# Will this change to a Trainium2 kernel pass its check?

The kernel runs 3 model parts in a row (ditxl, bertb, codegen350) on the 8 cores of one Trainium2 chip. It is written with Tile and Bass and kept as a source tree under src/, which a build step joins into one file. The check builds it, runs it in the instruction-level simulator with the race detector on, and compares the outputs with a reference. The source before the change passes.

## The change

~~~diff
--- a/src/bertb/loads.py
+++ b/src/bertb/loads.py
@@ -21,7 +21,9 @@
     for n in VECTORS:
         issue(c, AT[n], c.a[n][:], c.x[f"bertb_{KEYS[n]}"][:].partition_broadcast(MY_T))
 def late(c):
-    issue_parts(c, AT, "down", PARTS["down"], c.a["bw_down"][:], c.x["bertb_w_down"][:, :].rearrange("(k p) c -> p k c", p=128))
+    src = c.x["bertb_w_down"][:, :].rearrange("(m p r) c -> p m r c", p=128, r=4)
+    for m, n in enumerate(names("down", PARTS["down"])):
+        issue(c, AT[n], c.a["bw_down"][:, 4 * m : 4 * m + 4, :], src[:, m])
 def parts(weight):
     return [AT[n] for n in names(weight, PARTS[weight])]
 
--- a/src/bertb/mlp.py
+++ b/src/bertb/mlp.py
@@ -7,21 +7,25 @@
 from src.bertb.config import D, EPS, HM, KT, MY_T, T
 from src.bertb.loads import AT, parts
 from src.ditxl import mlp as ditxl
+from src.ditxl.loads import AT as DIT
 ALU, AF = mybir.AluOpType, mybir.ActivationFunctionType
 WIDE = 8 * MY_T
 OUT = ((6, slice(0, MY_T)), (7, slice(64, 64 + MY_T)))
+def hidden(m):
+    return slice(512 * (m // 4) + m % 4, 512 * (m // 4) + 512, 4)
 def up_pe(c):
     for i in parts("up"):
         c.pe.wait_ge(*landed(c, i))
     c.pe.wait_ge(c.s.bp_dve, 5)
     for i in range(3):
         outs = [c.a.bank(3 + i)[:, MY_T * m : MY_T * m + MY_T] for m in range(8)]
-        w = lambda m, k: c.a["bw_up"][:, k, 128 * (8 * i + m) : 128 * (8 * i + m) + 128]
+        w = lambda m, k: c.a["bw_up"][:, k, hidden(8 * i + m)]
         by_tiles(c.nc, outs, w, lambda m, k: c.a["bx1T"][:, MY_T * k : MY_T * k + MY_T], KT).then_inc(c.s.bu_pe, 1)
 def up_dve(c):
+    c.dve.wait_ge(*landed(c, DIT["bup"]))
     for i in range(3):
         c.dve.wait_ge(c.s.bu_pe, i + 1)
-        bias = c.a["cols2"][:, 8 * i : 8 * i + 8].unsqueeze(2).to_broadcast([128, 8, MY_T])
+        bias = c.a["bup_cols"][:, 8 * i : 8 * i + 8].unsqueeze(2).to_broadcast([128, 8, MY_T])
         ps = c.a.bank(3 + i)[:, 0:WIDE]
         c.dve.tensor_tensor(ps.rearrange("p (m t) -> p m t", m=8), ps.rearrange("p (m t) -> p m t", m=8), bias, ALU.add).then_inc(c.s.bu_dve, 1)
 def up_act(c):
--- a/src/codegen350/loads.py
+++ b/src/codegen350/loads.py
@@ -1,5 +1,5 @@
 from src.bertb.mlp import y_all
-from src.common.exchange import PER_SEND, PER_SHARED
+from src.common.exchange import PER_SHARED
 from src.common.stream import issue, issue_parts, names
 from src.bertb.loads import AT as EARLY, LOADS as BEFORE
 from src.codegen350.config import B, I, J, PARTS
@@ -29,12 +29,11 @@
     cache(c, "k", a["ck"], x["codegen350_k_past"])
     issue(c, AT["bd"], a["cbd"][:], x["codegen350_b_down"][:].partition_broadcast(B))
 def late(c):
-    c.sp.wait_ge(c.s.bd_pe, 1)
-    c.sp.wait_ge(c.s.rx_x3, PER_SEND)
     issue_parts(c, AT, "down", 2, c.a["cw_down"][:], c.x["codegen350_w_down"][:, :].rearrange("(k p) c -> p k c", p=128))
     for i in (0, 1):
         src = c.x["codegen350_w_o"][:, :].rearrange("(h e) c -> e h c", h=2)
         issue(c, AT[f"o{i}"], c.a["cw_o"][64 * i : 64 * i + 64, :, :], src)
+    c.sp.wait_ge(c.s.bd_pe, 1)
     cache(c, "v", c.a["cv"], c.x["codegen350_v_past"])
 def rows(c):
     c.sp.wait_ge(c.s.rx_y1, PER_SHARED)
--- a/src/common/consts.py
+++ b/src/common/consts.py
@@ -7,7 +7,7 @@
         ("rows", (128, 128), BF),
         ("cols", (128, 128), F32),
         ("mask24", (48, 24), F32), ("hsel", (48, 128), F32), ("ones_f", (128, 1), F32), ("mhalf", (128, 2), F32), ("junk", (128, 2), F32),
-        ("shift", (48, 96), BF), ("rows2", (24, 128), BF), ("cols2", (128, 24), F32),
+        ("shift", (48, 96), BF), ("bup_cols", (128, 24), BF),
     ]],
 }
 def where(g, t, pattern, base, step, op=ALU.is_equal):
--- a/src/ditxl/loads.py
+++ b/src/ditxl/loads.py
@@ -1,8 +1,8 @@
 from concourse import bass
 from src.common.stream import issue, issue_parts, names
 from src.ditxl.config import D, HALF, MY_T
-ROWS = ["b_mod", "up", "up64", "bq", "bk", "bga", "bba", "bbq", "bbk", "cg", "cb", "cup", "bup"]
-NAMES = ["x3", "cond", "cond16", "mod", "mod16", "x4", *ROWS, "x5", "x0", "x1", "x2", "wq", "wk", "wv", "mod_b", "mod16_b", "bv"]
+ROWS = ["b_mod", "up", "up64", "bq", "bk", "bga", "bba", "bbq", "bbk", "cg", "cb", "cup"]
+NAMES = ["x3", "cond", "cond16", "mod", "mod16", "x4", *ROWS, "x5", "x0", "x1", "x2", "wq", "wk", "wv", "mod_b", "mod16_b", "bv", "bup"]
 NAMES += [*names("wo", 3), "own1", "own0", "bo", "bd", *names("w_up", 3), *names("w_down", 2), "w_down64"]
 AT = {n: i for i, n in enumerate(NAMES)}
 LOADS = len(NAMES)
@@ -32,7 +32,6 @@
         ("cg", "codegen350_g_a", 87, 8), ("cb", "codegen350_b_a", 95, 8), ("cup", "codegen350_b_up", 103, 4),
     ):
         vector(name, key, at, n, 128)
-    load("bup", a["rows2"][:], x["bertb_b_up"].rearrange("(n p) -> n p", p=128))
     for i in (5, 0, 1, 2):
         tile(i)
     for n in "qkv":
@@ -40,6 +39,7 @@
     load("mod_b", a["dw_mod"][:, 2 * D :], w[0:128, 2 * D :])
     load("mod16_b", a["dw_mod16"][:, 2 * D :], w[128:144, 2 * D :])
     load("bv", a["dbv"][:], x["ditxl_b_v"][:].partition_broadcast(128))
+    load("bup", a["bup_cols"][:].rearrange("p (m r) -> p m r", r=4), x["bertb_b_up"].rearrange("(m p r) -> p m r", p=128, r=4))
     issue_parts(c, AT, "wo", 3, a["dw_o"][:], x["ditxl_w_o"][:, :].rearrange("(k p) c -> p k c", p=128))
     pid = c.sp.partition_id()
     load("own1", a["dx_own"][0:48, :], x["ditxl_x"][bass.ds(pid * 48 + HALF, 48), :])
--- a/src/ditxl/mod.py
+++ b/src/ditxl/mod.py
@@ -37,7 +37,7 @@
     for n in ROWS:
         c.pe.wait_ge(*landed(c, AT[n]))
     c.pe.wait_ge(c.s.const, 2)
-    transposes(c.nc, c.a.bank16(1)[:, 0:152], [c.a["rows"][:], c.a["rows2"][:]], c.a["id_b"]).then_inc(c.s.m_pe, 1)
+    transposes(c.nc, c.a.bank16(1)[:, 0:128], [c.a["rows"][:]], c.a["id_b"]).then_inc(c.s.m_pe, 1)
 def first_act(c):
     c.act.wait_ge(c.s.m_pe, 1)
     c.act.copy(c.a["dmod_part"][:, 0:18], c.a.bank(0)[:, 0:18]).then_inc(c.s.m_act, 1)
@@ -48,7 +48,6 @@
     cols = c.a["cols"]
     c.dve.wait_ge(c.s.m_pe, 2)
     c.dve.tensor_copy(cols[:], c.a.bank16(1)[:, 0:128])
-    c.dve.tensor_copy(c.a["cols2"][:], c.a.bank16(1)[:, 128:152])
     c.dve.drain()
     c.dve.tensor_scalar(cols[:, BERT_Q : BERT_Q + 6], cols[:, BERT_Q : BERT_Q + 6], BERT_SCALE, None, op0=ALU.mult)
     for at in (COL_MOD + 9, COL_MOD + 36):
~~~

## Review

The diff drops the rx_x3 wait in late of src/codegen350/loads.py, moves the bd_pe wait behind the down and o loads, and replaces rows2 and cols2 by bup_cols. Which lines of src/ set or wait on bd_pe and rx_x3, and which place or name cw_down, cw_o, cv, bup_cols, rows2 and cols2?

~~~text
$ grep -rnE 'bd_pe|rx_x3|cw_down|cw_o|"cv"|a\.cv|rows2|cols2|bw_down|bup_cols' src
src/ditxl/mod.py:40:    transposes(c.nc, c.a.bank16(1)[:, 0:152], [c.a["rows"][:], c.a["rows2"][:]], c.a["id_b"]).then_inc(c.s.m_pe, 1)
src/ditxl/mod.py:51:    c.dve.tensor_copy(c.a["cols2"][:], c.a.bank16(1)[:, 128:152])
src/ditxl/loads.py:35:    load("bup", a["rows2"][:], x["bertb_b_up"].rearrange("(n p) -> n p", p=128))
src/schedule.py:17:    with section(c, "bertb", late=[(c.s.rx_y, PER_SHARED, "dy_dram"), (c.s.rx_x3, PER_SEND, "bxT3_all")]):
src/common/consts.py:10:        ("shift", (48, 96), BF), ("rows2", (24, 128), BF), ("cols2", (128, 24), F32),
src/bertb/mlp.py:24:        bias = c.a["cols2"][:, 8 * i : 8 * i + 8].unsqueeze(2).to_broadcast([128, 8, MY_T])
src/bertb/mlp.py:36:    proj.two_chunks(c, lhsTs, [c.a["bw_down"][:, m, :] for m in range(HM)], OUT).then_inc(c.s.bd_pe, 1)
src/bertb/mlp.py:40:    transposes(c.nc, c.a.bank16(0)[:, 0 : KT * MY_T], ins, c.a["id_b"]).then_inc(c.s.bd_pe, 1)
src/bertb/mlp.py:43:    v.wait_ge(s.bd_pe, 1)
src/bertb/mlp.py:57:    v.wait_ge(s.bd_pe, 2)
src/bertb/mlp.py:66:    exchange.gather(c, a["bxT3_all"][:], a["bxT3"][:], s.rx_x3)
src/bertb/mlp.py:72:    c.pool.wait_ge(c.s.rx_x3, exchange.PER_SEND)
src/bertb/plan.py:9:    "r6": [[("bw_down", (128, HM, D), BF)]],
src/bertb/loads.py:24:    issue_parts(c, AT, "down", PARTS["down"], c.a["bw_down"][:], c.x["bertb_w_down"][:, :].rearrange("(k p) c -> p k c", p=128))
src/codegen350/mlp.py:37:            c.pe.matmul(c.a.bank(PARTS[n])[0:B, :], c.a["chidT"][:, m, :], c.a["cw_down"][:, m, at(n)], start=m == 0, stop=False)
src/codegen350/mlp.py:44:            last = c.pe.matmul(c.a.bank(PARTS[n])[0:B, :], c.a["cmixT"][:, h, :], c.a["cw_o"][:, h, at(n)], start=False, stop=h == 1)
src/codegen350/attn.py:83:            v = a["cv"][:, g % I, g // I, 128 * pair : 128 * pair + 128]
src/codegen350/plan.py:8:    "r5": [[("cw_up", (128, KT, 512), BF), ("cw_down", (128, HM, D), BF), ("cw_o", (128, 2, D), BF)]],
src/codegen350/plan.py:9:    "r6": [[("cv", (128, I, 2, 256), BF)]],
src/codegen350/loads.py:32:    c.sp.wait_ge(c.s.bd_pe, 1)
src/codegen350/loads.py:33:    c.sp.wait_ge(c.s.rx_x3, PER_SEND)
src/codegen350/loads.py:34:    issue_parts(c, AT, "down", 2, c.a["cw_down"][:], c.x["codegen350_w_down"][:, :].rearrange("(k p) c -> p k c", p=128))
src/codegen350/loads.py:37:        issue(c, AT[f"o{i}"], c.a["cw_o"][64 * i : 64 * i + 64, :, :], src)
src/codegen350/loads.py:38:    cache(c, "v", c.a["cv"], c.x["codegen350_v_past"])
src/codegen350/qkv.py:13:    engine.wait_ge(c.s.rx_x3, PER_SEND)
~~~

The output showed cw_up, cw_down and cw_o in r5 and cv in r6 of src/codegen350/plan.py, bw_down in r6 of src/bertb/plan.py, and one cols2 reader, src/bertb/mlp.py:24. From those two plans: which other tiles do the plan files put into the regions r0 to r9, and which code sizes or places the regions?

~~~text
$ grep -rnE '"r[0-9]+"|REGIONS|regions|\bHM\b.*=|\bKT\b.*=|PARTS *=|MY_T\b.* = ' src
src/ditxl/config.py:4:KT = D // 128
src/ditxl/config.py:7:MY_T = T // 8
src/ditxl/plan.py:4:    "r1": [[("dw_mod", (128, 6 * D), BF), ("dw_mod16", (16, 6 * D), BF)]],
src/ditxl/plan.py:5:    "r2": [[("dx", (128, 6, D), BF), ("dhT", (128, KT, T), BF)]],
src/ditxl/plan.py:6:    "r3": [[("dw_qkv", (128, KT, 3, MY_E), BF)]],
src/ditxl/plan.py:7:    "r4": [[("dw_o", (128, KT, D), BF)], [("drecv", (MY_T, 8, D), BF)]],
src/ditxl/plan.py:8:    "r5": [[("dw_up", (128, KT, HID), BF), ("dw_down", (128, 5, D), BF)]],
src/ditxl/plan.py:9:    "r6": [
src/ditxl/mod.py:9:PARTS = ((slice(0, 128), slice(0, 1)), (slice(0, 16), slice(1, 2)))
src/common/arena.py:6:SIZES = {"const": 8192, "r1": 36864, "r2": 27648, "r3": 9216, "r4": 20736, "r5": 21888, "r6": 36864, "act": 30720, "kt": 20480}
src/common/arena.py:7:REGIONS, _at = {}, FIRST
src/common/arena.py:9:    REGIONS[_name] = (_at, _bytes)
src/common/arena.py:16:                base, size = REGIONS[region]
src/bertb/config.py:4:KT = D // 128
src/bertb/config.py:5:MY_T = T // 8
src/bertb/config.py:7:HM = 3072 // 128
src/bertb/plan.py:5:    "r1": [[("bw_up", (128, KT, HM * 128), BF)]],
src/bertb/plan.py:6:    "r2": [[("bw_qkv", (128, 3, KT, D), BF)]],
src/bertb/plan.py:7:    "r3": [[("bw_o", (128, KT, D), BF)]],
src/bertb/plan.py:8:    "r4": [[("bxT3_all", (128, 8, KT * MY_T), BF)]],
src/bertb/plan.py:9:    "r6": [[("bw_down", (128, HM, D), BF)]],
src/bertb/loads.py:6:PARTS = {"up": 6, "q": 2, "k": 2, "v": 2, "o": 2, "down": 6, "next_up": 2}
src/bertb/qkv.py:55:    v.scalar_tensor_tensor(a["bqT"][:, :, 0:MY_T], tiles(a.bank(2)[:, 0 : KT * MY_T]), SCALE, columns(c, COL_Q, KT), op0=ALU.mult, op1=ALU.add).then_inc(s.bq_dve, 1)
src/codegen350/config.py:4:PARTS = 4
src/codegen350/config.py:8:KT = D // 128
src/codegen350/config.py:10:HM = 4
src/codegen350/mlp.py:10:PARTS = (2, 3)
src/codegen350/plan.py:4:    "r1": [[("ckT", (128, TURNED, 128), BF), ("crot", (128, 4, 32, 16), F32), ("cwq2", (128, 2, KT, 128), BF)]],
src/codegen350/plan.py:5:    "r2": [[("ck", (128, I, 2, 256), BF)]],
src/codegen350/plan.py:6:    "r3": [[("cw", (128, 3, KT, 128), BF), ("ccos", (128, 16), BF), ("csin", (128, 16), BF)]],
src/codegen350/plan.py:7:    "r4": [[("bxT3_stays", (128, 2304), BF), ("crows", (B, 768), BF), ("cbd", (B, D), BF)]],
src/codegen350/plan.py:8:    "r5": [[("cw_up", (128, KT, 512), BF), ("cw_down", (128, HM, D), BF), ("cw_o", (128, 2, D), BF)]],
src/codegen350/plan.py:9:    "r6": [[("cv", (128, I, 2, 256), BF)]],
src/codegen350/qkv.py:38:            last = pe.matmul(out, w, a["chT"][:, k, :], start=opens and k == 0, stop=k == KT - 1, skip_group_check=True)
~~~

The plans put dw_up and dw_down of ditxl in r5, shared with cw_up, cw_down and cw_o, and bw_down in r6, shared with cv; src/common/arena.py:6-16 sizes the regions. src/schedule.py:17 names rx_x3 in a list called late. In what order does src/schedule.py issue the sections?

~~~text
$ cat -n src/schedule.py | sed -n '1,60p'
1	from src.bertb import layer as bertb
2	from src.bertb.plan import PLAN as BERTB
3	from src.codegen350 import layer as codegen350
4	from src.codegen350.plan import PLAN as CODEGEN350
5	from src.common import consts
6	from src.common.arena import Arena
7	from src.common.exchange import PER_SEND, PER_SHARED
8	from src.common.order import Ctx, section
9	from src.ditxl import layer as ditxl
10	from src.ditxl.plan import PLAN as DITXL
11	def program(tc, ins, outs):
12	    nc = tc.nc
13	    a = Arena(nc, [consts.PLAN, DITXL, BERTB, CODEGEN350])
14	    c = Ctx(tc, a, ins)
15	    with section(c, "ditxl"):
16	        ditxl.run(c)
17	    with section(c, "bertb", late=[(c.s.rx_y, PER_SHARED, "dy_dram"), (c.s.rx_x3, PER_SEND, "bxT3_all")]):
18	        bertb.run(c)
19	    with section(c, "codegen350", late=[(c.s.rx_y1, PER_SHARED, "by_dram")]):
20	        codegen350.run(c)
21	    y, by_owner = outs[0], a.made["dy_dram"][:, :].rearrange("(r h i) d -> h r i d", r=8, h=2)
22	    with tc.If(nc.sync.partition_id() == 0):
23	        for half, lo in ((0, 384), (1, 0)):
24	            nc.sync.dma_start(out=y[lo : lo + 384, :].rearrange("(r i) d -> r i d", i=48), in_=by_owner[half])
25	        nc.sync.dma_start(out=outs[1][:, :], in_=a.made["by_dram"][:, :])
26	    nc.sync.dma_start(out=outs[2][:, :], in_=a["cy"][:])
~~~

src/schedule.py:17 gives section bertb the late pairs rx_y with dy_dram and rx_x3 with bxT3_all; that file did not show where the late loads are issued. It imports section from src.common.order. What does section do at its start and end, which engines are ordered there, and what do the late pairs do?

~~~text
$ cat -n src/common/order.py | sed -n '1,60p'
1	from contextlib import contextmanager
2	def steps(c, order, table):
3	    for step in order.split():
4	        f = table[step[0]]
5	        f(c, int(step[1:])) if step[1:] else f(c)
6	@contextmanager
7	def section(c, name, late=()):
8	    done = {}
9	    c.a.used.clear()
10	    with c.tc.tile_critical(name=name, done=done):
11	        yield
12	        for n, engine in (("pe", c.pe), ("act", c.act), ("dve", c.dve), ("pool", c.pool)):
13	            engine.drain().then_inc(getattr(c.s, f"end_{name}_{n}"), 1)
14	        late = {n: (sem, count) for sem, count, n in late}
15	        used = [t[:] for n, t in c.a.used.items() if n not in late] + [c.a.psum[:]]
16	        for n in ("pe", "act", "dve", "pool"):
17	            done[getattr(c.s, f"end_{name}_{n}"), 1] = used
18	        for n, key in late.items():
19	            done[key] = [c.a.made[n][:]]
20	class Sems:
21	    def __init__(self, tc):
22	        self.__dict__["tc"] = tc
23	    def __getattr__(self, name):
24	        self.__dict__[name] = self.tc.alloc_semaphore(f"k_{name}", fresh=name.startswith("rx"))
25	        return self.__dict__[name]
26	class Ctx:
27	    def __init__(self, tc, arena, ins):
28	        self.tc, self.nc, self.a, self.x = tc, tc.nc, arena, ins
29	        self.pe, self.act, self.dve, self.pool, self.sp = tc.nc.tensor, tc.nc.scalar, tc.nc.vector, tc.nc.gpsimd, tc.nc.sync
30	        self.s = Sems(tc)
31	        self.ring = [getattr(self.s, f"load{i}") for i in range(24)]
~~~

section wraps its body in tile_critical and, at lines 12-19, drains pe, act, dve and pool and declares the used tiles done on their end semaphores, with sp absent from that list. Which lines of src/ call late or define issue and landed, and which place the r5 and r6 tiles of dw_up, dw_down and the names that follow src/ditxl/plan.py:9?

~~~text
$ grep -rnE 'late\(|late$|loads\.|def (issue|landed|names|issue_parts|used)|make\(|dw_down|dw_up|"(dw_down64|r6|kt|act|const)"|\("d[a-z_0-9]+", \(|two_chunks' src
src/ditxl/layer.py:15:    loads.first(c)
src/ditxl/layer.py:23:    consts.make(c)
src/ditxl/mlp.py:18:        w = c.a["dw_up"][:, k, 128 * m : 128 * m + HT[m]]
src/ditxl/mlp.py:24:    warm(c, 20, c.a["dw_up"][:, 0, 0:512])
src/ditxl/mlp.py:56:            last = c.pe.matmul(c.a.bank(DOWN[q % 6])[:, 0:CHUNK], hid, c.a["dw_down"][:, m, at(ORDER[i])], start=m == 0, stop=m == 4)
src/ditxl/mlp.py:70:    c.pool.memset(c.a["dw_down"][64:128, 4, :], 0.0).then_inc(c.s.d_pool, 1)
src/ditxl/mlp.py:84:    warm(c, 4, c.a["dw_down"][:, 0, 0:512], bank=DOWN[0])
src/ditxl/mlp.py:102:    return c.a.dram("dy_dram", (T, D), BF)
src/ditxl/plan.py:4:    "r1": [[("dw_mod", (128, 6 * D), BF), ("dw_mod16", (16, 6 * D), BF)]],
src/ditxl/plan.py:5:    "r2": [[("dx", (128, 6, D), BF), ("dhT", (128, KT, T), BF)]],
src/ditxl/plan.py:6:    "r3": [[("dw_qkv", (128, KT, 3, MY_E), BF)]],
src/ditxl/plan.py:7:    "r4": [[("dw_o", (128, KT, D), BF)], [("drecv", (MY_T, 8, D), BF)]],
src/ditxl/plan.py:8:    "r5": [[("dw_up", (128, KT, HID), BF), ("dw_down", (128, 5, D), BF)]],
src/ditxl/plan.py:9:    "r6": [
src/ditxl/plan.py:10:        [("dqk", (72, 2, 2, T), BF), ("dv", (128, 6, 2, E + 1), BF), ("dpT", (128, 2, 6, T), BF), ("dp", (128, 4, T), BF)],
src/ditxl/plan.py:11:        [("dh2_all", (128, 8, KT * MY_T), BF), ("dhidT", (128, 5, T), BF), ("dsend", (128, 6, D), BF)],
src/ditxl/plan.py:13:    "kt": [[("dgap", (128, 2304), BF),
src/ditxl/plan.py:14:            ("dgate2", (MY_T, D), F32), ("dgate5", (MY_T, D), F32), ("dx1", (MY_T, D), F32)]],
src/ditxl/plan.py:15:    "act": [[
src/ditxl/plan.py:16:        ("dy", (MY_T, D), BF),
src/ditxl/plan.py:17:        ("dcond", (128, 2), BF), ("dtanh", (128, 2), F32), ("dsilu", (128, 2), BF),
src/ditxl/plan.py:18:        ("dmod_part", (128, 54), F32), ("dmod_all", (128, 8, 18), F32), ("dmod_all2", (128, 8, 36), F32), ("dmod", (128, 54), F32), ("dmod_b", (128, 54), BF),
src/ditxl/plan.py:19:        ("dst", (128, 6, 18), F32), ("dmv", (128, 6, 2), F32), ("drstd", (128, 6), F32), ("dnb", (128, 6), F32), ("dbq", (72, 2), F32),
src/ditxl/plan.py:20:        ("dnmax", (128, 12), F32), ("drinv", (MY_T, 16), F32), ("dbv", (128, MY_E), BF),
src/ditxl/plan.py:21:        ("dx_own", (MY_T, D), BF), ("dbo", (1, D), BF), ("dbd", (MY_T, D), BF),
src/ditxl/plan.py:22:        ("dxn2", (MY_T, D), BF), ("dmix", (MY_T, 8, MY_E), BF), ("dmix_all", (MY_T, 8, MY_E), BF),
src/ditxl/plan.py:24:        ("dtmp", (MY_T, CHUNK), F32),
src/ditxl/loads.py:49:    issue_parts(c, AT, "w_up", 3, a["dw_up"][:], x["ditxl_w_up"][:, :].rearrange("(k p) c -> p k c", p=128))
src/ditxl/loads.py:51:    issue_parts(c, AT, "w_down", 2, a["dw_down"][:, 0:4, :], wd[0:512, :].rearrange("(k p) c -> p k c", p=128))
src/ditxl/loads.py:52:    load("w_down64", a["dw_down"][0:64, 4, :], wd[512:576, :])
src/common/arena.py:6:SIZES = {"const": 8192, "r1": 36864, "r2": 27648, "r3": 9216, "r4": 20736, "r5": 21888, "r6": 36864, "act": 30720, "kt": 20480}
src/common/stream.py:1:def landed(c, i):
src/common/stream.py:3:def issue(c, i, out, src):
src/common/stream.py:8:def names(name, n):
src/common/stream.py:10:def issue_parts(c, at, name, n, out, src):
src/common/order.py:12:        for n, engine in (("pe", c.pe), ("act", c.act), ("dve", c.dve), ("pool", c.pool)):
src/common/order.py:16:        for n in ("pe", "act", "dve", "pool"):
src/common/consts.py:5:    "const": [[
src/common/consts.py:15:def make(c):
src/common/blocks.py:9:def accumulate(nc, out, pairs):
(56 lines in all)
~~~

src/ditxl/plan.py:8-11 puts dw_up and dw_down in r5 and dh2_all, dhidT and dsend in r6, and src/ditxl/mlp.py:56 reads dw_down on PE; the cut list did not show the callers of late. It did place issue, landed, names and issue_parts in src/common/stream.py. How do these functions number, wait on and queue the loads that the diff reorders?

~~~text
$ cat -n src/common/stream.py | sed -n '1,30p'
1	def landed(c, i):
2	    return c.ring[i % len(c.ring)], 16 * (i // len(c.ring) + 1)
3	def issue(c, i, out, src):
4	    r = len(c.ring)
5	    if i >= r:
6	        c.sp.wait_ge(c.ring[i % r], 16 * (i // r))
7	    c.sp.dma_start(out=out, in_=src).then_inc(c.ring[i % r], 16)
8	def names(name, n):
9	    return [f"{name}.{i}" for i in range(n)]
10	def issue_parts(c, at, name, n, out, src):
11	    step = out.shape[1] // n
12	    for i, part in enumerate(names(name, n)):
13	        cols = slice(step * i, step * i + step)
14	        issue(c, at[part], out[:, cols], src[:, cols])
~~~

issue makes load i wait until load i-24 has added 16 on its ring semaphore, and every load goes to sp.dma_start in program order, so sp's position counts. From the functions late in the diff: who calls late, and in which section does the sp stream reach the loads of cw_down, cw_o and cv?

~~~text
$ grep -rnE '\blate\b|loads\.|import loads|as [a-z_]*loads|\bLOADS\b|c\.sp\.|s\.bd_pe|next_up' src
src/ditxl/layer.py:5:from src.bertb import loads as bertb
src/ditxl/layer.py:6:from src.codegen350 import loads as codegen350
src/ditxl/layer.py:15:    loads.first(c)
src/ditxl/loads.py:8:LOADS = len(NAMES)
src/ditxl/loads.py:24:    c.sp.wait_ge(c.s.const, 1)
src/ditxl/loads.py:44:    pid = c.sp.partition_id()
src/schedule.py:17:    with section(c, "bertb", late=[(c.s.rx_y, PER_SHARED, "dy_dram"), (c.s.rx_x3, PER_SEND, "bxT3_all")]):
src/schedule.py:19:    with section(c, "codegen350", late=[(c.s.rx_y1, PER_SHARED, "by_dram")]):
src/common/stream.py:6:        c.sp.wait_ge(c.ring[i % r], 16 * (i // r))
src/common/stream.py:7:    c.sp.dma_start(out=out, in_=src).then_inc(c.ring[i % r], 16)
src/common/order.py:7:def section(c, name, late=()):
src/common/order.py:14:        late = {n: (sem, count) for sem, count, n in late}
src/common/order.py:15:        used = [t[:] for n, t in c.a.used.items() if n not in late] + [c.a.psum[:]]
src/common/order.py:18:        for n, key in late.items():
src/bertb/layer.py:5:from src.codegen350 import loads as codegen, prep
src/bertb/layer.py:11:    loads.vectors(c)
src/bertb/layer.py:13:    loads.late(c)
src/bertb/layer.py:15:    codegen.late(c)
src/bertb/mlp.py:36:    proj.two_chunks(c, lhsTs, [c.a["bw_down"][:, m, :] for m in range(HM)], OUT).then_inc(c.s.bd_pe, 1)
src/bertb/mlp.py:40:    transposes(c.nc, c.a.bank16(0)[:, 0 : KT * MY_T], ins, c.a["id_b"]).then_inc(c.s.bd_pe, 1)
src/bertb/mlp.py:43:    v.wait_ge(s.bd_pe, 1)
src/bertb/mlp.py:57:    v.wait_ge(s.bd_pe, 2)
src/bertb/loads.py:5:from src.ditxl.loads import LOADS as BEFORE
src/bertb/loads.py:6:PARTS = {"up": 6, "q": 2, "k": 2, "v": 2, "o": 2, "down": 6, "next_up": 2}
src/bertb/loads.py:7:NAMES = [n for w in ("up", "q", "k", "v", "o", "next_up", *VECTORS, "down") for n in (names(w, PARTS[w]) if w in PARTS else [w])]
src/bertb/loads.py:9:LOADS = BEFORE + len(NAMES)
src/bertb/loads.py:13:    c.sp.wait_ge(c.s.m_pe, 3)
src/bertb/loads.py:15:    c.sp.wait_ge(c.s.q_pe, 10)
src/bertb/loads.py:16:    c.sp.wait_ge(c.s.rx_h2c, PER_SEND)
src/bertb/loads.py:23:def late(c):
src/bertb/qkv.py:72:    c.sp.wait_ge(c.s.rx_k, exchange.PER_SEND)
src/bertb/qkv.py:73:    c.sp.wait_ge(c.s.rx_v, exchange.PER_SHARED)
src/bertb/qkv.py:74:    c.sp.dma_start(out=c.a["bv_all"][:], in_=v_all(c)[:, :].rearrange("(s p) (h e) -> p s h e", p=128, h=HEADS)).then_inc(c.s.bv_in, 16)
src/codegen350/layer.py:8:    loads.rows(c)
src/codegen350/mlp.py:14:    for i in parts("next_up"):
src/codegen350/loads.py:4:from src.bertb.loads import AT as EARLY, LOADS as BEFORE
src/codegen350/loads.py:10:LOADS = BEFORE + len(NAMES)
src/codegen350/loads.py:20:    c.sp.wait_ge(c.s.u_pe, 10)
src/codegen350/loads.py:21:    issue_parts(c, EARLY, "next_up", 2, c.a["cw_up"][:], c.x["codegen350_w_up"][:, :].rearrange("(k p) c -> p k c", p=128))
src/codegen350/loads.py:24:    c.sp.wait_ge(s.bp_pe, 3)
(45 lines in all)
~~~

codegen.late is called at src/bertb/layer.py:15, after loads.late at line 13. Hazards: cw_down and cw_o overwriting dw_up and dw_down too early, cv overwriting bw_down, a bup wait met early, sp blocking. From Arena in src/schedule.py: how does src/common/arena.py allocate these tiles?

~~~text
$ cat -n src/common/arena.py | sed -n '1,60p'
1	from concourse import mybir
2	BF, F32 = mybir.dt.bfloat16, mybir.dt.float32
3	SIZE = {BF: 2, F32: 4}
4	BANK = 512
5	FIRST = 16512
6	SIZES = {"const": 8192, "r1": 36864, "r2": 27648, "r3": 9216, "r4": 20736, "r5": 21888, "r6": 36864, "act": 30720, "kt": 20480}
7	REGIONS, _at = {}, FIRST
8	for _name, _bytes in SIZES.items():
9	    REGIONS[_name] = (_at, _bytes)
10	    _at += _bytes
11	class Arena:
12	    def __init__(self, nc, plans):
13	        self.nc, self.where, self.made, self.used = nc, {}, {}, {}
14	        for plan in plans:
15	            for region, tenants in plan.items():
16	                base, size = REGIONS[region]
17	                for tenant in tenants:
18	                    at = 0
19	                    for name, shape, dtype in tenant:
20	                        assert name not in self.where, name
21	                        self.where[name] = (base + at, shape, dtype)
22	                        n = SIZE[dtype]
23	                        for d in shape[1:]:
24	                            n *= d
25	                        at += -(-n // 32) * 32
26	                    assert at <= size, (region, [t[0] for t in tenant], at, size)
27	        slab = nc.alloc_sbuf_tensor("arena", [128, sum(SIZES.values()) // 2], BF)
28	        assert nc.sbuf_base <= FIRST + sum(SIZES.values()) + 32, (nc.sbuf_base, slab)
29	        self.psum = nc.alloc_psum_tensor("psum", [128, 8 * BANK], F32)
30	    def __getitem__(self, name):
31	        if name not in self.made:
32	            offset, shape, dtype = self.where[name]
33	            self.made[name] = self.nc.alloc_sbuf_tensor_at(name, list(shape), dtype, offset=offset)
34	        self.used[name] = self.made[name]
35	        return self.made[name]
36	    def dram(self, name, shape, dtype):
37	        if name not in self.made:
38	            self.made[name] = self.nc.dram_tensor(name, list(shape), dtype, addr_space="Shared")
39	        self.used[name] = self.made[name]
40	        return self.made[name]
41	    def bank(self, i, n=1):
42	        return self.psum[:, i * BANK : (i + n) * BANK]
43	    def bank16(self, i, n=1):
44	        return self.bank(i, n).bitcast(BF)
~~~

Arena puts the tiles of the plans at fixed addresses with no slots: in r5, cw_down starts KT*512*2 bytes after the start of cw_up, inside the bytes of dw_up or dw_down. Ordering between sections therefore rests on tile_critical with done, seen in src/common/order.py:10. Where do the library's pages describe it, and do they say which engines wait for earlier sections?

~~~text
$ grep -rnE 'tile_critical|critical.*(done|wait)|done.*critical' docs
(library or docs, not printed)
~~~

docs/trainium-docs/programming-models/02-tile.md describes critical sections from line 118 on and shows done in use at line 140; Arena's fixed addresses leave ordering to that and the kernel's semaphores. With done given, does an engine such as sp wait at the entry of the bertb section for the end of ditxl, and on what terms?

~~~text
$ cat -n docs/trainium-docs/programming-models/02-tile.md | sed -n '114,184p'
(library or docs, not printed)
~~~

By the Tile page, done takes away the default wait at the entry, though some listed cases keep one. Before a body instruction, Tile waits for what earlier code did to its tensors; two placements by alloc_sbuf_tensor_at that share bytes and differ in name are ordered at the body's edges like one tensor, as long as the listed values are true. Between the instructions inside one body Tile puts no waits. So bertb's readers of bw_down count. The diff shows src/bertb/mlp.py importing ditxl's mlp: which ditxl functions and steps does src/bertb run, and what surrounds two_chunks?

~~~text
$ grep -rnE '^    [a-z_]+\.[a-z_]+\(c|steps\(|ditxl\.[a-z]|^from src.ditxl|": [a-z_]+\.|lhsTs|def down|s\.bd_|parts\("(down|next_up)|dw_|warm' src/bertb
src/bertb/proj.py:3:from src.common.blocks import transposes, warm
src/bertb/proj.py:12:def two_chunks(c, lhsTs, rhss, outs):
src/bertb/proj.py:13:    n_k = len(lhsTs)
src/bertb/proj.py:14:    for k, (l, r) in enumerate(zip(lhsTs, rhss)):
src/bertb/proj.py:28:    lhsTs = [a["bmixT"][:, MY_T * k : MY_T * k + MY_T] for k in range(KT)]
src/bertb/proj.py:29:    two_chunks(c, lhsTs, [a["bw_o"][:, k, :] for k in range(KT)], OUT).then_inc(s.bp_pe, 1)
src/bertb/proj.py:32:    warm(c, 12, a["bw_up"][:, 0, 0:512], bank=2)
src/bertb/proj.py:41:    norms.stats(c.nc, a["bx1"][:], CHUNK, a["bst"][:], a["bmv"][:]).then_inc(sem, count)
src/bertb/proj.py:51:    norms.shift_scale(c.nc, a["bxn"][:], a["bx1"][:], a["bmv"][:, 0:1], a["brstd"][:]).then_inc(s.bp_dve, 1)
src/bertb/proj.py:61:    norms.rstd(c, a["brstd"][:], a["bmv"][:, 1:2], EPS).then_inc(s.b_pool, 1)
src/bertb/layer.py:2:from src.common.blocks import preload, warm
src/bertb/layer.py:11:    loads.vectors(c)
src/bertb/layer.py:12:    qkv.values_sp(c)
src/bertb/layer.py:13:    loads.late(c)
src/bertb/layer.py:14:    codegen.run(c)
src/bertb/layer.py:15:    codegen.late(c)
src/bertb/layer.py:16:    qkv.pool(c)
src/bertb/layer.py:17:    qkv.residual(c)
src/bertb/layer.py:18:    proj.pool(c)
src/bertb/layer.py:19:    mlp.dit_send(c)
src/bertb/layer.py:20:    mlp.pool(c)
src/bertb/layer.py:21:    prep.turn(c, c.pool, 0, c.s.ct_pool)
src/bertb/layer.py:22:    prep.twice(c)
src/bertb/layer.py:24:    prep.clear(c)
src/bertb/layer.py:25:    qkv.pe(c)
src/bertb/layer.py:26:    warm(c, 8, c.a["bw_qkv"][:, 0, 0, 0:512])
src/bertb/layer.py:27:    steps(c, PE, {"S": attn.scores_pe, "T": attn.turn_pe, "X": attn.mix_pe})
src/bertb/layer.py:28:    proj.pe(c)
src/bertb/layer.py:29:    mlp.up_pe(c)
src/bertb/layer.py:30:    mlp.down_pe(c)
src/bertb/layer.py:31:    mlp.columns_pe(c)
src/bertb/layer.py:32:    prep.keys_pe(c, range(prep.FILLS))
src/bertb/layer.py:37:    mlp.up_act(c)
src/bertb/layer.py:38:    prep.keys_out(c, (0, 1, 2, 3, 4, 5, 6, 8, 10))
src/bertb/layer.py:39:    qkv.dve(c)
src/bertb/layer.py:40:    steps(c, DVE, {"S": attn.max_dve, "T": attn.turn_dve, "X": attn.mix_dve})
src/bertb/layer.py:41:    proj.dve(c)
src/bertb/layer.py:42:    mlp.up_dve(c)
src/bertb/layer.py:43:    prep.turn(c, c.dve, 1, c.s.ct_dve)
src/bertb/layer.py:44:    mlp.dve(c)
(71 lines in all)
~~~

layer.py:11-15 puts codegen.late on sp behind values_sp, and pattern dw_ matched none of the 40 of 71 lines shown; those lines did not show the body of down_pe or dit_send. For cv over bw_down and the new row order: what do src/bertb/mlp.py's down_pe, columns_pe and dit_send read, and what precedes the first bd_pe increment?

~~~text
$ cat -n src/bertb/mlp.py | sed -n '18,77p'
18	        outs = [c.a.bank(3 + i)[:, MY_T * m : MY_T * m + MY_T] for m in range(8)]
19	        w = lambda m, k: c.a["bw_up"][:, k, 128 * (8 * i + m) : 128 * (8 * i + m) + 128]
20	        by_tiles(c.nc, outs, w, lambda m, k: c.a["bx1T"][:, MY_T * k : MY_T * k + MY_T], KT).then_inc(c.s.bu_pe, 1)
21	def up_dve(c):
22	    for i in range(3):
23	        c.dve.wait_ge(c.s.bu_pe, i + 1)
24	        bias = c.a["cols2"][:, 8 * i : 8 * i + 8].unsqueeze(2).to_broadcast([128, 8, MY_T])
25	        ps = c.a.bank(3 + i)[:, 0:WIDE]
26	        c.dve.tensor_tensor(ps.rearrange("p (m t) -> p m t", m=8), ps.rearrange("p (m t) -> p m t", m=8), bias, ALU.add).then_inc(c.s.bu_dve, 1)
27	def up_act(c):
28	    for i in range(3):
29	        c.act.wait_ge(c.s.bu_dve, i + 1)
30	        c.act.activation(c.a["bhidT"][:, WIDE * i : WIDE * i + WIDE], c.a.bank(3 + i)[:, 0:WIDE], AF.Gelu_apprx_tanh).then_inc(c.s.bu_act, 1)
31	def down_pe(c):
32	    for i in parts("down"):
33	        c.pe.wait_ge(*landed(c, i))
34	    c.pe.wait_ge(c.s.bu_act, 3)
35	    lhsTs = [c.a["bhidT"][:, MY_T * m : MY_T * m + MY_T] for m in range(HM)]
36	    proj.two_chunks(c, lhsTs, [c.a["bw_down"][:, m, :] for m in range(HM)], OUT).then_inc(c.s.bd_pe, 1)
37	def columns_pe(c):
38	    c.pe.wait_ge(c.s.bd_dve, 4)
39	    ins = [c.a["bxn"][:, 128 * k : 128 * k + 128] for k in range(KT)]
40	    transposes(c.nc, c.a.bank16(0)[:, 0 : KT * MY_T], ins, c.a["id_b"]).then_inc(c.s.bd_pe, 1)
41	def dve(c):
42	    a, s, v = c.a, c.s, c.dve
43	    v.wait_ge(s.bd_pe, 1)
44	    v.wait_ge(s.b_pool, 4)
45	    proj.add_rows(c, OUT, s.bd_dve, 1)
46	    for n in ("bgm", "bbm"):
47	        v.wait_ge(*landed(c, AT[n]))
48	    v.drain()
49	    v.scalar_tensor_tensor(a["bt"][:], a["bx1"][:], a["bmv"][:, 0:1], a["bgm"][:], op0=ALU.subtract, op1=ALU.mult)
50	    v.wait_ge(s.b_pool, 5)
51	    v.drain()
52	    v.scalar_tensor_tensor(a["by"][:], a["bt"][:], a["brstd"][:], a["bbm"][:], op0=ALU.mult, op1=ALU.add).then_inc(s.bd_dve, 1)
53	    v.drain()
54	    norms.stats(c.nc, a["by"][:], 256, a["bst"][:], a["bmv"][:], again=(0,)).then_inc(s.bd_dve, 1)
55	    v.wait_ge(s.b_pool, 6)
56	    norms.shift_scale(c.nc, a["bxn"][:], a["by"][:], a["bmv"][:, 0:1], a["brstd"][:]).then_inc(s.bd_dve, 1)
57	    v.wait_ge(s.bd_pe, 2)
58	    v.tensor_copy(a["bxT3"][:], a.bank16(0)[:, 0 : KT * MY_T]).then_inc(s.bd_dve, 1)
59	def pool(c):
60	    a, s, g = c.a, c.s, c.pool
61	    g.wait_ge(s.bd_dve, 1)
62	    norms.rstd(c, a["brstd"][:], a["bmv"][:, 1:2], EPS).then_inc(s.b_pool, 1)
63	    g.wait_ge(s.bd_dve, 3)
64	    norms.rstd(c, a["brstd"][:], a["bmv"][:, 1:2], EPS).then_inc(s.b_pool, 1)
65	    g.wait_ge(s.bd_dve, 5)
66	    exchange.gather(c, a["bxT3_all"][:], a["bxT3"][:], s.rx_x3)
67	def dit_send(c):
68	    for i in parts("down"):
69	        c.pool.wait_ge(*landed(c, i))
70	    ditxl.y_send(c)
71	def y_send(c):
72	    c.pool.wait_ge(c.s.rx_x3, exchange.PER_SEND)
73	    exchange.gather_rows(c, y_all(c)[:, :], c.a["by"][:], c.s.rx_y1)
74	def y_all(c):
75	    return c.a.dram("by_dram", (T, D), BF)
~~~

Those lines showed down_pe's 24-slice two_chunks as the first bd_pe increment, columns_pe as the second behind bd_dve 4, and dit_send waiting on the down loads before ditxl.y_send, whose body was not shown. Open: two_chunks' last matmul, strided-slice acceptance and ditxl.y_send's reads. Does the changed kernel pass build, race detector and comparison?

## Verdict

1. The change permutes bertb's hidden rows, loads the bias straight into bup_cols, and lets cw_down and cw_o load without bd_pe and rx_x3.
2. r5: cw_down and cw_o reuse bytes of dw_up or dw_down. Listed PE readers lie in src/ditxl/mlp.py:18-84; codegen.late runs in bertb (src/bertb/layer.py:15). src/common/order.py:12-17 lists used tiles at the end semaphores after drains; by the Tile page, a body instruction waits for earlier work on an alias that alloc_sbuf_tensor_at placed under another name, if the listed values are true. This orders the loads without rx_x3. ditxl.y_send, called from bertb, was not read: a small open risk.
3. r6: cv reuses bw_down inside the same body, where Tile puts no waits between the instructions. The bd_pe wait stays before cv; src/bertb/mlp.py:36 increments first, line 40 later. That the last matmul covers both chunks is likely, not read.
4. Semaphores: bup gets index 28, ring 4, value 32. src/common/stream.py:5-7 makes load 52 wait for 32, so no other load meets it. Dropping an sp wait adds no cycle; down_pe needs loads issued at layer.py:13, before codegen.late.
5. Values: hidden(m), the weight view and the bias view all give row 512*(m//4)+4p+m%4, and lines 35-36 pair the same m. The bias was BF16 in rows2 already.
6. The heaviest risk, r5, is closed by Tile's alias order; acceptance of strided weights is likely. It passes.

Forecast: passes.

## The check

~~~text
tile_stack_ditxl_bertb_codegen350.py: 37 modules, 1682 lines
Relative error of output 0 in the simulator: 2.482e-03
Relative error of output 1 in the simulator: 4.500e-03
Relative error of output 2 in the simulator: 6.053e-03
1 passed
~~~

## What the pass rests on

The check passed, with relative errors 2.482e-03, 4.500e-03 and 6.053e-03 for outputs 0, 1 and 2; a pass does not show which order carries it. From the hunk in src/codegen350/loads.py: which lines stand before cache for v, what order do NAMES and cache give its loads, and does any wait besides bd_pe stand before them?

~~~text
$ cat -n src/codegen350/loads.py | sed -n '1,45p'
1	from src.bertb.mlp import y_all
2	from src.common.exchange import PER_SHARED
3	from src.common.stream import issue, issue_parts, names
4	from src.bertb.loads import AT as EARLY, LOADS as BEFORE
5	from src.codegen350.config import B, I, J, PARTS
6	def blocks(name):
7	    return [f"{name}{part}{j}" for part in range(PARTS) for j in range(J)]
8	NAMES = ["cos", "sin", "wq", "wk", "wv", *blocks("k"), "bd", *names("down", 2), "o0", "o1", *blocks("v")]
9	AT = {n: BEFORE + i for i, n in enumerate(NAMES)}
10	LOADS = BEFORE + len(NAMES)
11	def cache(c, name, out, past):
12	    n = I // PARTS
13	    for part in range(PARTS):
14	        for j in range(J):
15	            first = I * j + n * part
16	            src = past[first : first + n].rearrange("b h (p s) e -> p (b h) (s e)", s=4)
17	            dst = out[32 * j : 32 * j + 32, n * part : n * part + n].rearrange("p i h f -> p (i h) f")
18	            issue(c, AT[f"{name}{part}{j}"], dst, src)
19	def early_up(c):
20	    c.sp.wait_ge(c.s.u_pe, 10)
21	    issue_parts(c, EARLY, "next_up", 2, c.a["cw_up"][:], c.x["codegen350_w_up"][:, :].rearrange("(k p) c -> p k c", p=128))
22	def run(c):
23	    a, x, s = c.a, c.x, c.s
24	    c.sp.wait_ge(s.bp_pe, 3)
25	    for n in ("cos", "sin"):
26	        issue(c, AT[n], a[f"c{n}"][:], x[f"codegen350_{n}"][0, :].partition_broadcast(128))
27	    for i, n in enumerate("qkv"):
28	        issue(c, AT[f"w{n}"], a["cw"][:, i, :, :], x[f"codegen350_w_{n}"][:, :].rearrange("(k p) c -> p k c", p=128))
29	    cache(c, "k", a["ck"], x["codegen350_k_past"])
30	    issue(c, AT["bd"], a["cbd"][:], x["codegen350_b_down"][:].partition_broadcast(B))
31	def late(c):
32	    issue_parts(c, AT, "down", 2, c.a["cw_down"][:], c.x["codegen350_w_down"][:, :].rearrange("(k p) c -> p k c", p=128))
33	    for i in (0, 1):
34	        src = c.x["codegen350_w_o"][:, :].rearrange("(h e) c -> e h c", h=2)
35	        issue(c, AT[f"o{i}"], c.a["cw_o"][64 * i : 64 * i + 64, :, :], src)
36	    c.sp.wait_ge(c.s.bd_pe, 1)
37	    cache(c, "v", c.a["cv"], c.x["codegen350_v_past"])
38	def rows(c):
39	    c.sp.wait_ge(c.s.rx_y1, PER_SHARED)
40	    c.sp.dma_start(out=c.a["crows"][:], in_=y_all(c)[288:384, :]).then_inc(c.s.cx_in, 16)
~~~

The bd_pe wait at line 36 stands in late before cache for v; load v00 is entry 26 and entries 18 to 23 of NAMES already wait for the six bw_down loads 24 earlier, so the ring orders writes but no PE read. Does the kernel fail when this wait is taken away, and with which message?

The wait for bd_pe 1 at src/codegen350/loads.py:36 guards bw_down, which cv overwrites in r6. Both are used inside the bertb body, where Tile adds no order between aliases. The ring waits of src/common/stream.py:6 show the bw_down loads landed before cv is issued, but say nothing of the matmuls of two_chunks. Without the wait, nothing makes sp wait for PE's reads of bw_down before it issues the cv loads, so the write and the read are unordered.

~~~diff
--- a/src/codegen350/loads.py
+++ b/src/codegen350/loads.py
@@ -33,7 +33,6 @@
     for i in (0, 1):
         src = c.x["codegen350_w_o"][:, :].rearrange("(h e) c -> e h c", h=2)
         issue(c, AT[f"o{i}"], c.a["cw_o"][64 * i : 64 * i + 64, :, :], src)
-    c.sp.wait_ge(c.s.bd_pe, 1)
     cache(c, "v", c.a["cv"], c.x["codegen350_v_past"])
 def rows(c):
     c.sp.wait_ge(c.s.rx_y1, PER_SHARED)
~~~

The run should fail on the bytes shared by cv and bw_down: likely a RaceCondition between a cv load on sp and a down_pe matmul, or else a read of bw_down refused as potentially conflicting with cv.

~~~text
tile_stack_ditxl_bertb_codegen350.py: 37 modules, 1681 lines
E   concourse.bass_interp.WorkerRaceCondition: Worker process crashed during simulation: 1 (exit code 1), 2 (exit code 1), 3 (exit code 1), 4 (exit code 1), 5 (exit code 1), 6 (exit code 1), 7 (exit code 1), 8 (exit code 1)
E   Worker 1 raised bass_rust.RaceCondition: Single-core race (core 0)
E   WRITE(timed_kernel/cv_1758) without proper synchronization with prior op READ(timed_kernel/bw_down_1685) which is PE instruction #1136, but this WRITE is only synchronized with PE instructions through #973. The current op is SDMA packets on HWDGE queue of SP (qSPDynamicHW) engines 0,1,2,3,4,5,6,7,8,9,10,11,12,13,14,15 (#98 on engine 0).
E   Prior Instruction I-2272 :  PE Matmult wait:S[k_bu_act]>=3 out=[dt.float32@psum_set+3072:[[4096, 48], [1, 384]]] in=[dt.bfloat16@timed_kernel/bw_down_1685_set:[[18432, 128], [1, 384]], dt.bfloat16@timed_kernel/bhidT_2271_set:[[1152, 128], [1, 48]]] start_tensor_calc=True stop_tensor_calc=False tile_size=(128, 64) tile_position=(0, 0)  layer=timed_kernel
E   Current Instruction I-1760 :  SP DMACopy wait:S[k_load1]>=64 out=[dt.bfloat16@timed_kernel/cv_1758_set:[[12288, 32], [256, 12], [1, 256]]] in=[dt.bfloat16@codegen350_v_past_set:[[256, 32], [8192, 12], [1, 256]]] queue=qSPDynamicHW mode=Copy oob_is_err=True cce_op=AluOpType.bypass single_packet=False ant_dge_precooked=True  update:S[k_load1]+=16 layer=timed_kernel
E   Prior READ AP: PhysicalAccessPattern(ap=[[18432, 128], [1, 384]], offset=0, dtype=dt.bfloat16, dynamic_ap_info=None, memref='timed_kernel/bw_down_1685', memsetref='timed_kernel/bw_down_1685_set', shape_register=None, bass_ap=None)
E   Current WRITE AP: PhysicalAccessPattern(ap=[[12288, 32], [256, 12], [1, 256]], offset=0, dtype=dt.bfloat16, dynamic_ap_info=None, memref='timed_kernel/cv_1758', memsetref='timed_kernel/cv_1758_set', shape_register=None, bass_ap=None)
E   Shadow view of prior READ:1799
E   Shadow view of current WRITE:1935
E   Prior Instruction Traceback:
E     File "test_sim_stack_ditxl_bertb_codegen350.py", line 1161, in test_tile_stack_ditxl_bertb_codegen350
E       _rtest()
E     File "test_sim_stack_ditxl_bertb_codegen350.py", line 867, in test_tile_stack_ditxl_bertb_codegen350
E       _ret = tile_stack_ditxl_bertb_codegen350_kernel(tc, ins, outs)
E     File "src/main.py:7, in tile_stack_ditxl_bertb_codegen350_kernel
E       schedule__program(tc, ins, outs)
E     File "src/schedule.py:18, in schedule__program
E       bertb_layer__run(c)
E     File "src/bertb/layer.py:30, in bertb_layer__run
E       bertb_mlp__down_pe(c)
E     File "src/bertb/mlp.py:40, in bertb_mlp__down_pe
E       bertb_proj__two_chunks(c, lhsTs, [c.a["bw_down"][:, m, :] for m in range(bertb_config__HM)], bertb_mlp__OUT).then_inc(c.s.bd_pe, 1)
E     File "src/bertb/proj.py:17, in bertb_proj__two_chunks
E       last = c.pe.matmul(c.a.bank(bank)[rows, 0:bertb_config__CHUNK], l, r[:, bertb_proj__at(n)], start=k == 0, stop=k == n_k - 1)
E   Current Instruction Traceback:
E     File "test_sim_stack_ditxl_bertb_codegen350.py", line 1161, in test_tile_stack_ditxl_bertb_codegen350
E       _rtest()
E     File "test_sim_stack_ditxl_bertb_codegen350.py", line 867, in test_tile_stack_ditxl_bertb_codegen350
E       _ret = tile_stack_ditxl_bertb_codegen350_kernel(tc, ins, outs)
E     File "src/main.py:7, in tile_stack_ditxl_bertb_codegen350_kernel
E       schedule__program(tc, ins, outs)
E     File "src/schedule.py:18, in schedule__program
E       bertb_layer__run(c)
E     File "src/bertb/layer.py:15, in bertb_layer__run
E       codegen350_loads__late(c)
E     File "src/codegen350/loads.py:36, in codegen350_loads__late
E       codegen350_loads__cache(c, "v", c.a["cv"], c.x["codegen350_v_past"])
E     File "src/codegen350/loads.py:18, in codegen350_loads__cache
E       common_stream__issue(c, codegen350_loads__AT[f"{name}{part}{j}"], dst, src)
E     File "src/common/stream.py:7, in common_stream__issue
E       c.sp.dma_start(out=out, in_=src).then_inc(c.ring[i % r], 16)
E   caused by RuntimeError: in instruction I-1760: OpDebugInfo(OpDebugInfoData { op_name: None, tensorizer_id: None, filename: Some("tile_stack_ditxl_bertb_codegen350.py"), lineno: Some(314), bass_funcname: Some("common_stream__issue"), kernel_name: Some("test_tile_stack_ditxl_bertb_codegen350:timed_kernel"), 
E   (The other workers' errors are in this exception's `raised`, and on stderr.)
1 failed
~~~

## Why

In the changed kernel, `late` in src/codegen350/loads.py issues the cw_down and cw_o loads first and waits for bd_pe 1 before the cv loads. cv and bw_down share region r6, and the first bd_pe increment comes from the `two_chunks` call of down_pe in src/bertb/mlp.py, whose matmuls read bw_down. With that wait in place the check passed; with that wait alone removed, worker 1 raised RaceCondition: a cv write on SP's queue against a PE read of bw_down. The runs do not isolate what orders cw_down and cw_o in r5 after dw_up and dw_down, nor the bup load or the permuted hidden rows; the pass covers them together. In these runs, reuse of bw_down's bytes by cv within the bertb section held with the bd_pe wait ahead of the cv loads, and raced without it.

Read before the verdict: src/schedule.py:1-60, src/common/order.py:1-60, src/common/stream.py:1-30, src/common/arena.py:1-60, docs/trainium-docs/programming-models/02-tile.md:114-184, src/bertb/mlp.py:18-77.
